# Will this change to a Trainium2 kernel pass its check?

The kernel runs 3 model parts in a row (bertl, mixerl, mpt1b) on the 8 cores of one Trainium2 chip. It is written with Tile and Bass and kept as a source tree under src/, which a build step joins into one file. The check builds it, runs it in the instruction-level simulator with the race detector on, and compares the outputs with a reference. The source before the change passes.

## The change

~~~diff
--- a/src/bertl/attention.py
+++ b/src/bertl/attention.py
@@ -1,55 +1,48 @@
+from itertools import chain
 from src.bertl import inproj, probs, scores
 from src.common.order import run, weave
 from src.common.section import Section
-def _uses(k, s, names, pairs):
-    names = names + [n for n in sorted(k.used, key=str) if isinstance(n, str)]
-    pairs = sorted({*pairs, *(n for n in k.used if not isinstance(n, str))})
-    k.used.clear()
-    for line in (s.pe, s.act, s.dve, s.pool):
-        if line.n:
-            s.ends(line.last(), *(k.a[n] for n in names), *(k.a.pairs[i] for i in pairs))
-def columns_early(k):
+def columns(k):
     nc, a, s = k.nc, k.a, k.s
     out = a.bank(7)[:, :22]
     s.dve.wait(s.pe.mark(nc.tensor.matmul(out, lhsT=a["vecs0"][:], rhs=a["ident"][:22, :22], start=True, stop=True)))
     k.free[7] = s.dve.mark(nc.vector.tensor_copy(out=a["cols0"][:], in_=out))
     s.act.wait(k.free[7])
-QK = ["q0", "q1", "kk", "k0", "k1"]
-def head0(k):
-    with Section(k, "head0") as s:
-        for j in range(3):
-            inproj.flip_tile(k, j)
-        columns_early(k)
-        run(inproj.queries_keys(k, 0, 0))
-        for j in range(3, 5):
-            inproj.flip_tile(k, j)
-        run(inproj.queries_keys(k, 0, 320))
-        _uses(k, s, [f"x{j}" for j in range(5)] + ["xT0", "ident", "wq", "wk", "cols0", "vecs0", "q0", "kk"], range(4))
-def head1(k):
-    with Section(k, "head1") as s:
-        scores.split(k, 0)
-        other = scores.both(k, 0, ((0, 4), (4, 1)))
-        for j in range(5, 8):
-            inproj.flip_tile(k, j, dve=False)
-            run(other, 2)
-        weave(inproj.queries_keys(k, 1, 0), other, 2)
-        for j in range(8, 10):
-            inproj.flip_tile(k, j, dve=False)
-            run(other, 2)
-        weave(inproj.queries_keys(k, 1, 320), other, 2)
-        scores.split(k, 1)
-        run(other)
-        other = scores.both(k, 1, ((0, 1), (1, 4)))
-        for b in range(2):
-            weave(inproj.values(k, b), other, 2)
-        run(other)
-        names = [f"x{j}" for j in range(5, 10)] + ["xT0", "xT1", "ident", "wq", "wk", "wv", "cols0", "v", "bv", "nm", "part"]
-        _uses(k, s, names + QK, range(4))
-def mix(k, chunk):
-    if k.mixing is None:
-        k.mixing = probs.pipeline(k)
-    with Section(k, f"mix{chunk}") as s:
-        while next(k.mixing) < chunk:
+def project(k):
+    flips = lambda tiles, dve: chain(*(inproj.flip_tile(k, j, dve) for j in tiles))
+    run(flips(range(3), True))
+    columns(k)
+    run(inproj.queries_keys(k, 0, 0, dve=True))
+    run(flips((3, 4), True))
+    run(inproj.queries_keys(k, 0, 320, dve=True))
+    other = scores.both(k, 0, ((0, 4), (4, 1)))
+    weave(flips((5, 6, 7), False), other)
+    weave(inproj.queries_keys(k, 1, 0), other)
+    weave(flips((8, 9), False), other)
+    run(other)
+    scores.rows(k)
+    last = inproj.queries_keys(k, 1, 320)
+    run(last, 3)
+    scores.rows(k)
+    run(last)
+    other = scores.both(k, 1, ((0, 1), (1, 4)))
+    weave(inproj.values(k, 0), other)
+    scores.rows(k)
+    weave(inproj.values(k, 1), other, 2)
+    run(other)
+    scores.rows(k)
+def attention(k):
+    a = k.a
+    with Section(k, "attention") as s:
+        project(k)
+        steps = probs.pipeline(k)
+        while next(steps) < 2:
             pass
-        _uses(k, s, [], [])
+        s.ends(s.dve.last(), a["mixA"])
+        run(steps)
+        names = [f"x{j}" for j in range(10)] + [f"p{i}" for i in range(4)]
+        names += ["xT0", "xT1", "ident", "wq", "wk", "wv", "vecs0", "cols0", "q0", "q1", "k0", "k1", "v", "bv", "nm", "part", "ls", "rec"]
+        for line in (s.pe, s.act, s.dve):
+            s.ends(line.last(), *(a[n] for n in names), *a.pairs)
+        s.ends(s.dve.last(), a["mixB"])
 
--- a/src/bertl/inproj.py
+++ b/src/bertl/inproj.py
@@ -21,21 +21,35 @@
             s.act.wait(full)
             k.free[i] = s.act.mark(nc.scalar.copy(out=dst, in_=src))
         k.xt_ready[j].append(k.free[i])
+        yield
 def turn(k):
     k.turns += 1
     return 4 + k.turns % 2
-def queries_keys(k, b, c0):
+def queries_keys(k, b, c0, dve=False):
     nc, a, s = k.nc, k.a, k.s
-    for w, bias, out in (("wq", "b_q", "q0"), ("wk", "b_k", "kk")):
+    cols = slice(b * 640 + c0, b * 640 + c0 + 320)
+    for w, bias, out in (("wq", "b_q", "q"), ("wk", "b_k", "k")):
         i = turn(k)
         bank = a.bank(i)[:, :320]
         s.pe.wait(k.free[i], *(m for j in range(5 if c0 else 3) for m in k.xt_ready[5 * b + j]))
         for n in range(8):
             mm = nc.tensor.matmul(bank, lhsT=a[w][:, n, :], rhs=a[f"xT{b}"][:, n, c0 : c0 + 320], start=n == 0, stop=n == 7)
-        s.act.wait(s.pe.mark(mm))
-        col = a["cols0"][:, COL[bias] : COL[bias] + 1]
-        k.free[i] = s.act.mark(nc.scalar.activation(out=a[out][:, b * 640 + c0 : b * 640 + c0 + 320], in_=bank, func=ACT.Identity, bias=col))
-        k.qk_ready[b] = k.free[i]
+            if n in (2, 5):
+                yield
+        full = s.pe.mark(mm)
+        for h in range(2):
+            hp = slice(64 * h, 64 * h + 64)
+            col = a["cols0"][hp, COL[bias] : COL[bias] + 1]
+            line = s.dve if h and dve else s.act
+            line.wait(full)
+            if h and dve:
+                inst = nc.vector.tensor_scalar(out=a[out + "1"][hp, cols], in0=bank[hp], scalar1=col, scalar2=None, op0=ALU.add)
+            else:
+                inst = nc.scalar.activation(out=a[f"{out}{h}"][hp, cols], in_=bank[hp], func=ACT.Identity, bias=col)
+            k.qk_ready[b, h] = line.mark(inst)
+        if dve:
+            s.pe.wait(k.qk_ready[b, 0])
+        k.free[i] = k.qk_ready[b, 1]
         yield
 def values(k, b):
     nc, a, s = k.nc, k.a, k.s
--- a/src/bertl/plan.py
+++ b/src/bertl/plan.py
@@ -26,9 +26,8 @@
     "wv": (154112, (128, 8, 128), BF, 0, 0),
     "q0": (156160, (128, 1280), BF, 0, 1),
     "q1": (158720, (128, 1280), BF, 0, 1),
-    "kk": (161280, (128, 1280), BF, 0, 1),
-    "k0": (163840, (128, 1280), BF, 0, 1),
-    "k1": (166400, (128, 1280), BF, 0, 1),
+    "k0": (161280, (128, 1280), BF, 0, 1),
+    "k1": (163840, (128, 1280), BF, 0, 1),
     "v": (168960, (128, 10, 256), BF, 0, 1),
     "nm": (174080, (128, 10, 128), BF, 0, 1),
     "mixA": (176640, (128, 8, 96), BF, 0, 1),
--- a/src/bertl/probs.py
+++ b/src/bertl/probs.py
@@ -15,7 +15,6 @@
     s.act.wait(s.pe.mark(mm), k.p_free[slot])
     e = s.act.mark(nc.scalar.activation(out=a[f"p{slot}"][:, :, :w], in_=a.pairs[i][:, :, :w], func=ACT.Exp, scale=0.125))
     k.free[2 * i] = k.free[2 * i + 1] = e
-    k.used |= {f"p{slot}", i, "q0", "q1", "k0", "k1"}
     return e, slot
 def add(k, c, r, e, slot):
     nc, a, s = k.nc, k.a, k.s
@@ -26,17 +25,21 @@
         lhsT = a["v"][:, 5 * b + r, 128 * h : 128 * h + 128]
         mm = nc.tensor.matmul(a.bank(bank + h)[:, :w], lhsT=lhsT, rhs=a[f"p{slot}"][:, h, :w], start=r == 0, stop=r == 4)
     k.p_free[slot] = k.summed = s.pe.mark(mm)
-    k.used |= {f"p{slot}", bank // 2, "v"}
 def divide(k, c):
     nc, a, s = k.nc, k.a, k.s
     _, _, n, group, m0, _ = CHUNKS[c]
     w, bank = n * 128, 4 + 2 * (c % 2)
-    b0, b1, ls, rec = a.bank(bank)[:, :w], a.bank(bank + 1)[:, :w], a["ls"][:64, :w], a["rec"][:, :w]
+    b0, b1, ls, rec = a.bank(bank)[:, :w], a.bank(bank + 1)[:, :w], a["ls"][:, :w], a["rec"][:, :w]
     s.act.wait(k.summed, k.rec_free)
-    s.act.wait(s.act.mark(nc.scalar.activation(out=ls, in_=b0[64:128], func=ACT.Ln)))
-    e = s.act.mark(nc.scalar.activation(out=rec[0:64], in_=ls, func=ACT.Exp, scale=-1.0))
+    m = s.act.mark(nc.scalar.activation(out=ls[0:64], in_=b0[64:128], func=ACT.Ln))
     s.dve.wait(k.summed, k.rec_free)
-    m = s.dve.mark(nc.vector.reciprocal(out=rec[64:128], in_=b1[0:64]))
+    if c < 2:
+        s.act.wait(m)
+        e = s.act.mark(nc.scalar.activation(out=rec[0:64], in_=ls[0:64], func=ACT.Exp, scale=-1.0))
+        m = s.dve.mark(nc.vector.reciprocal(out=rec[64:128], in_=b1[0:64]))
+    else:
+        s.act.wait(s.act.mark(nc.scalar.activation(out=ls[64:128], in_=b1[0:64], func=ACT.Ln)))
+        m = e = s.act.mark(nc.scalar.activation(out=rec, in_=ls, func=ACT.Exp, scale=-1.0))
     view = "p (j s q) -> p j s q"
     out = a["mix" + group][:].rearrange("p s (j q) -> p j s q", q=16)[:, m0 : m0 + n]
     for h, src, wait in ((1, b1, m), (0, b0, e)):
@@ -44,7 +47,6 @@
         s.dve.wait(wait)
         i0, i1 = (x[hp].rearrange(view, s=8, q=16) for x in (src, rec))
         k.free[bank + h] = k.rec_free = s.dve.mark(nc.vector.tensor_tensor(out=out[hp], in0=i0, in1=i1, op=ALU.mult))
-    k.used |= {bank // 2, "ls", "rec", "mix" + group}
 def pipeline(k):
     steps = [(c, r) for c in range(len(CHUNKS)) for r in range(5)]
     made, due, done = [], {}, -1
--- a/src/bertl/scores.py
+++ b/src/bertl/scores.py
@@ -1,22 +1,17 @@
+from src.bertl.inproj import turn
 from src.common.ctx import ALU, AX
-def split(k, b):
-    a, g, s = k.a, k.nc.gpsimd, k.s
-    c = slice(b * 640, (b + 1) * 640)
-    s.pool.wait(k.qk_ready[b])
-    for out, src in ((a["k0"][0:64, c], a["kk"][0:64, c]), (a["k1"][64:128, c], a["kk"][64:128, c]), (a["q1"][:, c], a["q0"][:, c])):
-        k.split_ready[b] = s.pool.mark(g.tensor_copy(out=out, in_=src))
-        s.pool.wait(k.split_ready[b])
 def maxima(k, b, i0, n):
-    nc, a = k.nc, k.a
+    nc, a, s = k.nc, k.a, k.s
     tiles = slice(5 * b + i0, 5 * b + i0 + n)
     keys = b * 640
     for i in range(n + 1):
         for h in range(2):
-            s, hp, bank = k.s, slice(64 * h, 64 * h + 64), a.bank(6 + h)
-            s.pe.wait(k.free[6 + h], k.qk_ready[b])
+            bank = a.bank(6 + h)
+            s.pe.wait(k.free[6 + h], k.qk_ready[b, h])
             for t in range(n) if i == n else (i,):
-                lhsT = a["q0"][hp, (5 * b + i0 + t) * 128 : (5 * b + i0 + t + 1) * 128]
-                out, rhs = (bank, a["kk"][hp, keys : keys + 512]) if i < n else (bank[:, t * 128 : (t + 1) * 128], a["kk"][hp, keys + 512 : keys + 640])
+                lhsT = a[f"q{h}"][:, (5 * b + i0 + t) * 128 : (5 * b + i0 + t + 1) * 128]
+                kh = a[f"k{h}"]
+                out, rhs = (bank, kh[:, keys : keys + 512]) if i < n else (bank[:, t * 128 : (t + 1) * 128], kh[:, keys + 512 : keys + 640])
                 mm = nc.tensor.matmul(out, lhsT=lhsT, rhs=rhs, start=True, stop=True)
             s.dve.wait(s.pe.mark(mm))
             if i < n:
@@ -25,19 +20,21 @@
                 out, src = a["part"][:, tiles, 1 - h, 1], bank[:, : n * 128].rearrange("p (t r) -> p t r", t=n)
             k.free[6 + h] = s.dve.mark(nc.vector.tensor_reduce(out=out, in_=src, axis=AX.X, op=ALU.max))
             yield
-    s = k.s
     s.dve.wait(k.free[6], k.free[7])
     dst = a["nm"][:, tiles, :].rearrange("p t (h z) -> p t h z", h=2)[:, :, :, 0]
     neg = s.dve.mark(nc.vector.tensor_reduce(out=dst, in_=a["part"][:, tiles], axis=AX.X, op=ALU.max, negate=True))
-    s.pe.wait(neg)
+    k.rows_due.append((b, i0, n, neg))
+def rows(k):
+    nc, a, s = k.nc, k.a, k.s
+    b, i0, n, neg = k.rows_due.pop(0)
+    i = turn(k)
+    s.pe.wait(k.free[i], neg)
     for t in range(n):
-        mm = nc.tensor.matmul(a.bank(6)[:, t * 128 : (t + 1) * 128], lhsT=a["nm"][:, 5 * b + i0 + t, :], rhs=a["ident"][:], start=True, stop=True)
-    s.act.wait(s.pe.mark(mm), k.split_ready[b])
+        mm = nc.tensor.matmul(a.bank(i)[:, t * 128 : (t + 1) * 128], lhsT=a["nm"][:, 5 * b + i0 + t, :], rhs=a["ident"][:], start=True, stop=True)
+    s.act.wait(s.pe.mark(mm))
     cols = slice((5 * b + i0) * 128, (5 * b + i0 + n) * 128)
-    nc.scalar.copy(out=a["q0"][64:65, cols], in_=a.bank(6)[64:65, : n * 128])
-    k.free[6] = s.act.mark(nc.scalar.copy(out=a["q1"][0:1, cols], in_=a.bank(6)[0:1, : n * 128]))
-    k.row_ready[b] = k.free[6]
-    yield
+    nc.scalar.copy(out=a["q0"][64:65, cols], in_=a.bank(i)[64:65, : n * 128])
+    k.free[i] = k.row_ready[b] = s.act.mark(nc.scalar.copy(out=a["q1"][0:1, cols], in_=a.bank(i)[0:1, : n * 128]))
 def both(k, b, parts):
     for i0, n in parts:
         yield from maxima(k, b, i0, n)
--- a/src/common/consts.py
+++ b/src/common/consts.py
@@ -8,8 +8,12 @@
         i = s.pool.mark(nc.gpsimd.affine_select(
             out=a["ident"][:], in_=a["ident"][:], compare_op=ALU.not_equal, fill=1.0, base=0, pattern=[[-1, 128]], channel_multiplier=1,
         ))
-        k0, k1 = a["k0"], a["k1"]
-        for ap, value in ((a["nm"][:], 0.0), (a["v"][:], 1.0), (k0[64:128], 0.0), (k1[0:64], 0.0), (k0[64:65], 1.0), (k1[0:1], 1.0)):
+        q0, q1, k0, k1 = (a[n] for n in ("q0", "q1", "k0", "k1"))
+        s.pool.wait(i)
+        for ap, value in (
+            (q0[64:128], 0.0), (q1[0:64], 0.0), (k0[64:128], 0.0), (k1[0:64], 0.0), (k0[64:65], 1.0), (k1[0:1], 1.0),
+            (a["nm"][:], 0.0), (a["v"][:], 1.0),
+        ):
             zeros = s.pool.mark(nc.gpsimd.memset(ap, value))
             s.pool.wait(zeros)
         nc.vector.memset(a["ones"][:], 1.0)
@@ -23,7 +27,7 @@
             for j in range(tiles):
                 m = s.dve.mark(nc.vector.tensor_copy(out=a[name][:, j, 16 * j : 16 * j + 16], in_=a["s16"][:]))
         s.ends(m, *(a[n] for n in ("ident", "ones", "s16", "selA", "selB")))
-        s.ends(zeros, *(a[n] for n in ("nm", "v", "k0", "k1")))
+        s.ends(zeros, q0, q1, k0, k1, a["nm"], a["v"])
 def columns(k, vecs, cols, bank):
     nc, a = k.nc, k.a
     at = a[vecs].shape[0]
--- a/src/common/ctx.py
+++ b/src/common/ctx.py
@@ -12,7 +12,6 @@
         self.free = [None] * 8
         self.turns = self.pair_turn = self.p_turn = self.unit = 0
         self.p_free = [None] * 4
-        self.used = set()
-        self.xt_ready, self.qk_ready, self.v_ready, self.split_ready, self.row_ready = {}, {}, {}, {}, {}
-        self.mixing = self.summed = self.rec_free = None
+        self.xt_ready, self.qk_ready, self.v_ready, self.row_ready, self.rows_due = {}, {}, {}, {}, []
+        self.summed = self.rec_free = None
 
--- a/src/schedule.py
+++ b/src/schedule.py
@@ -1,4 +1,5 @@
-from src.bertl import attention, rows
+from src.bertl import rows
+from src.bertl.attention import attention
 from src.bertl import config as bertl
 from src.bertl import loads as bertl_loads
 from src.bertl import plan as bertl_plan
@@ -51,13 +52,10 @@
 def first_link(k):
     a = k.a
     with Link(k, "attention", 4, [a[n][:] for n in ("recvA", "recvB", "allxA0", "allxA1")]) as link:
-        attention.head0(k)
-        attention.head1(k)
         rows.residual(k)
         rows.biases(k)
-        attention.mix(k, 2)
+        attention(k)
         link.scatter(a["recvA"][:], a["mixA"][:], "R p S t -> S p R t")
-        attention.mix(k, 3)
         k.nc.scalar.preload_act_table_set("gelu_apprx_tanh_and_others")
         link.scatter(a["recvB"][:], a["mixB"][:], "R p S t -> S p R t")
         rows.out_proj(k, "A")
~~~

## Review

The diff merges the head0, head1 and mix sections into one attention section and moves residual and biases before it. This look asks which files src/ holds, so that the section, order and memory code can be found.

~~~text
$ wc -l src/*
    1 src/NAME
   54 src/bertl/attention.py
    6 src/bertl/config.py
   58 src/bertl/inproj.py
   33 src/bertl/loads.py
   61 src/bertl/plan.py
   62 src/bertl/probs.py
  100 src/bertl/rows.py
   43 src/bertl/scores.py
  206 src/build.py
   37 src/common/arena.py
   35 src/common/consts.py
   17 src/common/ctx.py
   21 src/common/exchange.py
   27 src/common/flip.py
   11 src/common/layout.py
   37 src/common/mlp.py
   26 src/common/norms.py
   10 src/common/order.py
   14 src/common/plan.py
   45 src/common/section.py
   35 src/common/stream.py
    9 src/common/warm.py
    6 src/main.py
   45 src/mixerl/channels.py
    6 src/mixerl/config.py
    7 src/mixerl/loads.py
   26 src/mixerl/plan.py
   41 src/mixerl/tokens.py
    3 src/mpt1b/config.py
    6 src/mpt1b/loads.py
   16 src/mpt1b/plan.py
   54 src/mpt1b/rows.py
  156 src/schedule.py
 1314 total
~~~

The listing shows 34 files, with the section code in src/common/section.py of 45 lines. This look asks how Section marks, waits and ends are made, and what ends does with the tiles it is given.

~~~text
$ cat -n src/common/section.py | sed -n '1,45p'
1	class Line:
2	    def __init__(self, section, eng, sem):
3	        self.section, self.eng, self.sem, self.n, self.seen = section, eng, sem, 0, {}
4	    def mark(self, inst):
5	        inst.then_inc(self.sem, 1)
6	        self.n += 1
7	        return self, self.n
8	    def wait(self, *marks):
9	        for m in marks:
10	            if m is not None and m[0].section is self.section and self.seen.get(m[0], 0) < m[1]:
11	                self.eng.wait_ge(m[0].sem, m[1])
12	                self.seen[m[0]] = m[1]
13	    def last(self):
14	        return (self, self.n) if self.n else None
15	class Sems:
16	    def __init__(self, tc):
17	        names = ("pe", "act", "dve", "pool")
18	        self.sets = [{n: tc.alloc_semaphore(f"{n}_{i}") for n in names} for i in range(3)]
19	        self.turn = 0
20	    def take(self):
21	        self.turn += 1
22	        return self.sets[self.turn % len(self.sets)]
23	class Section:
24	    def __init__(self, k, name):
25	        self.k, self.name = k, name
26	    def __enter__(self):
27	        nc, sems = self.k.nc, self.k.sems.take()
28	        self.pe = Line(self, nc.tensor, sems["pe"])
29	        self.act = Line(self, nc.scalar, sems["act"])
30	        self.dve = Line(self, nc.vector, sems["dve"])
31	        self.pool = Line(self, nc.gpsimd, sems["pool"])
32	        self.done = {}
33	        self.k.s = self
34	        self.guard = self.k.tc.tile_critical(name=self.name, done=self.done)
35	        self.guard.__enter__()
36	        return self
37	    def ends(self, mark, *tensors):
38	        if mark[0].section is self:
39	            self.done.setdefault((mark[0].sem, mark[1]), []).extend(t[:] for t in tensors)
40	    def __exit__(self, *exc):
41	        if exc[0] is None:
42	            for line in (self.pe, self.act, self.dve, self.pool):
43	                if line.n:
44	                    self.done.setdefault((line.sem, line.n), [])
45	        return self.guard.__exit__(*exc)
~~~

Section takes one of three semaphore sets in turn, wait skips marks of another section, and ends fills done. Line.wait remembers what each engine has already waited for. The listing shows src/bertl/inproj.py with 58 lines, which the change edits. This look asks how flip_tile, turn, queries_keys and values use the PSUM banks and the k.free marks.

~~~text
$ cat -n src/bertl/inproj.py | sed -n '1,58p'
1	from src.bertl.config import COL
2	from src.common.ctx import ACT, ALU
3	def flip_tile(k, j, dve=True):
4	    nc, a, s = k.nc, k.a, k.s
5	    x, out = a[f"x{j}"], a[f"xT{j // 5}"]
6	    c = slice(j % 5 * 128, (j % 5 + 1) * 128)
7	    k.xt_ready[j] = []
8	    for half in range(2):
9	        i = 2 * (j % 2) + half
10	        bank = a.bank(i)
11	        s.pe.wait(k.free[i])
12	        for n in range(4):
13	            f = 4 * half + n
14	            mm = nc.tensor.matmul(bank[:, n * 128 : (n + 1) * 128], lhsT=x[:, f::8], rhs=a["ident"][:], start=True, stop=True)
15	        full = s.pe.mark(mm)
16	        src, dst = bank.rearrange("p (n t) -> p n t", n=4), out[:, 4 * half : 4 * half + 4, c]
17	        if half and dve:
18	            s.dve.wait(full)
19	            k.free[i] = s.dve.mark(nc.vector.tensor_copy(out=dst, in_=src))
20	        else:
21	            s.act.wait(full)
22	            k.free[i] = s.act.mark(nc.scalar.copy(out=dst, in_=src))
23	        k.xt_ready[j].append(k.free[i])
24	def turn(k):
25	    k.turns += 1
26	    return 4 + k.turns % 2
27	def queries_keys(k, b, c0):
28	    nc, a, s = k.nc, k.a, k.s
29	    for w, bias, out in (("wq", "b_q", "q0"), ("wk", "b_k", "kk")):
30	        i = turn(k)
31	        bank = a.bank(i)[:, :320]
32	        s.pe.wait(k.free[i], *(m for j in range(5 if c0 else 3) for m in k.xt_ready[5 * b + j]))
33	        for n in range(8):
34	            mm = nc.tensor.matmul(bank, lhsT=a[w][:, n, :], rhs=a[f"xT{b}"][:, n, c0 : c0 + 320], start=n == 0, stop=n == 7)
35	        s.act.wait(s.pe.mark(mm))
36	        col = a["cols0"][:, COL[bias] : COL[bias] + 1]
37	        k.free[i] = s.act.mark(nc.scalar.activation(out=a[out][:, b * 640 + c0 : b * 640 + c0 + 320], in_=bank, func=ACT.Identity, bias=col))
38	        k.qk_ready[b] = k.free[i]
39	        yield
40	def values(k, b):
41	    nc, a, s = k.nc, k.a, k.s
42	    for t0, n in ((0, 4), (4, 1)):
43	        i = turn(k)
44	        bank = a.bank(i)
45	        s.pe.wait(k.free[i], *(m for j in range(5) for m in k.xt_ready[5 * b + j]))
46	        for t in range(n):
47	            for f in range(8):
48	                lhsT = a[f"xT{b}"][:, f, (t0 + t) * 128 : (t0 + t + 1) * 128]
49	                mm = nc.tensor.matmul(bank[:, t * 128 : (t + 1) * 128], lhsT=lhsT, rhs=a["wv"][:, f, :], start=f == 0, stop=f == 7)
50	            if t < n - 1:
51	                yield
52	        s.dve.wait(s.pe.mark(mm))
53	        src = bank[:, : n * 128].rearrange("p (t h e) -> p t h e", t=n, h=2)
54	        bias = a["bv"][:].rearrange("p (h e) -> p h e", h=2).unsqueeze(1).broadcast_to([128, n, 2, 64])
55	        dst = a["v"][:, 5 * b + t0 : 5 * b + t0 + n, :].rearrange("p t (x e) -> p t x e", x=4)[:, :, 0:4:3, :]
56	        k.free[i] = s.dve.mark(nc.vector.tensor_tensor(out=dst, in0=src, in1=bias, op=ALU.add))
57	        k.v_ready[b] = k.free[i]
58	        yield
~~~

The inproj lines show flip_tile on banks 0 to 3 and turn on banks 4 and 5, while columns takes bank 7. This look asks how probs.pipeline orders units, chunks and banks.

~~~text
$ cat -n src/bertl/probs.py | sed -n '1,62p'
1	from src.common.ctx import ACT, ALU
2	LAG = 2
3	CHUNKS = ((0, 0, 3, "A", 0, 2), (0, 3, 2, "A", 3, 1), (1, 0, 1, "A", 5, 0), (1, 1, 4, "B", 0, 0))
4	def score(k, c, r):
5	    nc, a, s = k.nc, k.a, k.s
6	    b, t0, n = CHUNKS[c][:3]
7	    w = n * 128
8	    cols = slice((5 * b + t0) * 128, (5 * b + t0 + n) * 128)
9	    keys = slice((5 * b + r) * 128, (5 * b + r + 1) * 128)
10	    i = k.pair_turn = (k.pair_turn + 1) % 2
11	    slot = k.p_turn = (k.p_turn + 1) % 4
12	    s.pe.wait(k.free[2 * i], k.row_ready[b])
13	    for h in range(2):
14	        mm = nc.tensor.matmul(a.pairs[i][:, h, :w], lhsT=a[f"k{h}"][:, keys], rhs=a[f"q{h}"][:, cols], start=True, stop=True)
15	    s.act.wait(s.pe.mark(mm), k.p_free[slot])
16	    e = s.act.mark(nc.scalar.activation(out=a[f"p{slot}"][:, :, :w], in_=a.pairs[i][:, :, :w], func=ACT.Exp, scale=0.125))
17	    k.free[2 * i] = k.free[2 * i + 1] = e
18	    k.used |= {f"p{slot}", i, "q0", "q1", "k0", "k1"}
19	    return e, slot
20	def add(k, c, r, e, slot):
21	    nc, a, s = k.nc, k.a, k.s
22	    b, _, n = CHUNKS[c][:3]
23	    w, bank = n * 128, 4 + 2 * (c % 2)
24	    s.pe.wait(e, k.free[bank], k.free[bank + 1], k.v_ready[b])
25	    for h in range(2):
26	        lhsT = a["v"][:, 5 * b + r, 128 * h : 128 * h + 128]
27	        mm = nc.tensor.matmul(a.bank(bank + h)[:, :w], lhsT=lhsT, rhs=a[f"p{slot}"][:, h, :w], start=r == 0, stop=r == 4)
28	    k.p_free[slot] = k.summed = s.pe.mark(mm)
29	    k.used |= {f"p{slot}", bank // 2, "v"}
30	def divide(k, c):
31	    nc, a, s = k.nc, k.a, k.s
32	    _, _, n, group, m0, _ = CHUNKS[c]
33	    w, bank = n * 128, 4 + 2 * (c % 2)
34	    b0, b1, ls, rec = a.bank(bank)[:, :w], a.bank(bank + 1)[:, :w], a["ls"][:64, :w], a["rec"][:, :w]
35	    s.act.wait(k.summed, k.rec_free)
36	    s.act.wait(s.act.mark(nc.scalar.activation(out=ls, in_=b0[64:128], func=ACT.Ln)))
37	    e = s.act.mark(nc.scalar.activation(out=rec[0:64], in_=ls, func=ACT.Exp, scale=-1.0))
38	    s.dve.wait(k.summed, k.rec_free)
39	    m = s.dve.mark(nc.vector.reciprocal(out=rec[64:128], in_=b1[0:64]))
40	    view = "p (j s q) -> p j s q"
41	    out = a["mix" + group][:].rearrange("p s (j q) -> p j s q", q=16)[:, m0 : m0 + n]
42	    for h, src, wait in ((1, b1, m), (0, b0, e)):
43	        hp = slice(64 * h, 64 * h + 64)
44	        s.dve.wait(wait)
45	        i0, i1 = (x[hp].rearrange(view, s=8, q=16) for x in (src, rec))
46	        k.free[bank + h] = k.rec_free = s.dve.mark(nc.vector.tensor_tensor(out=out[hp], in0=i0, in1=i1, op=ALU.mult))
47	    k.used |= {bank // 2, "ls", "rec", "mix" + group}
48	def pipeline(k):
49	    steps = [(c, r) for c in range(len(CHUNKS)) for r in range(5)]
50	    made, due, done = [], {}, -1
51	    for i in range(len(steps) + LAG):
52	        if i < len(steps):
53	            made.append(score(k, *steps[i]))
54	        if i >= LAG:
55	            c, r = steps[i - LAG]
56	            add(k, c, r, *made[i - LAG])
57	            if r == 4:
58	                due[i + CHUNKS[c][5]] = c
59	        if i in due:
60	            done = due[i]
61	            divide(k, done)
62	        yield done
~~~

The plan fragment in the diff moves k0 onto the old kk bytes and k1 onto the old k0 bytes. This look asks for the whole of src/bertl/plan.py, to see every neighbour of the moved tiles and the lifetimes of each.

~~~text
$ cat -n src/bertl/plan.py | sed -n '1,61p'
1	from src.common.ctx import BF, F32
2	PLAN = {
3	    "part": (4384, (128, 10, 2, 2), F32, 0, 1),
4	    "bv": (4544, (128, 128), BF, 0, 0),
5	    "wo": (34816, (128, 8, 1024), BF, 0, 1),
6	    "hi": (34816, (96, 1024), BF, 2, 3),
7	    "lo": (36864, (96, 1024), BF, 2, 3),
8	    "hidB": (38912, (128, 4, 4, 128), BF, 3, 4),
9	    "wu": (51200, (128, 8, 512), BF, 0, 3),
10	    "wd": (59392, (128, 4, 1024), BF, 0, 4),
11	    "recvA": (86016, (128, 8, 96), BF, 0, 1),
12	    "recvB": (87552, (128, 8, 64), BF, 0, 1),
13	    "y0B": (86016, (64, 1024), BF, 4, 4),
14	    "allxA0": (88576, (128, 8, 8, 48), BF, 0, 2),
15	    "allxA1": (94720, (128, 8, 8, 48), BF, 0, 2),
16	    "allxB": (100864, (128, 8, 8, 64), BF, 1, 3),
17	    "xT0": (129536, (128, 8, 640), BF, 0, 0),
18	    "xT1": (139776, (128, 8, 640), BF, 0, 0),
19	    "s": (133632, (128, 1024), F32, 1, 2),
20	    "t": (137728, (128, 1024), F32, 1, 4),
21	    "s2": (141824, (128, 1024), F32, 1, 4),
22	    "x1TA": (145920, (128, 2, 8, 48), BF, 1, 1),
23	    "t2": (145920, (128, 1024), F32, 2, 4),
24	    "wq": (150016, (128, 8, 128), BF, 0, 0),
25	    "wk": (152064, (128, 8, 128), BF, 0, 0),
26	    "wv": (154112, (128, 8, 128), BF, 0, 0),
27	    "q0": (156160, (128, 1280), BF, 0, 1),
28	    "q1": (158720, (128, 1280), BF, 0, 1),
29	    "kk": (161280, (128, 1280), BF, 0, 1),
30	    "k0": (163840, (128, 1280), BF, 0, 1),
31	    "k1": (166400, (128, 1280), BF, 0, 1),
32	    "v": (168960, (128, 10, 256), BF, 0, 1),
33	    "nm": (174080, (128, 10, 128), BF, 0, 1),
34	    "mixA": (176640, (128, 8, 96), BF, 0, 1),
35	    "mixB": (178176, (128, 8, 64), BF, 0, 1),
36	    "xbA": (183808, (96, 1024), F32, 0, 1),
37	    "xbB": (187904, (64, 1024), F32, 0, 1),
38	    "xoA": (192000, (96, 1024), BF, 0, 0),
39	    "xoB": (194048, (64, 1024), BF, 0, 0),
40	    "nrmB": (192000, (64, 1024), BF, 1, 2),
41	    "nrmA": (196096, (96, 1024), BF, 1, 1),
42	    "r_bab": (198144, (96, 1024), F32, 0, 2),
43	    "x1TB": (202240, (128, 8, 64), BF, 2, 2),
44	    "hidA0": (203264, (128, 4, 3, 128), BF, 2, 2),
45	    "hidA1": (206336, (128, 4, 3, 128), BF, 2, 2),
46	    "y0A": (209408, (96, 1024), BF, 2, 4),
47	}
48	for _i, _n in enumerate(("bo", "ga", "ba", "gm", "bm", "bd")):
49	    PLAN["r_" + _n] = (67584 + 2048 * _i, (96, 1024), BF, 0, 4 if _n in ("gm", "bm") else 2)
50	for _i in range(4):
51	    PLAN[f"p{_i}"] = (109056 + 2048 * _i, (128, 2, 512), BF, 1, 1)
52	PLAN["ls"] = (117248, (128, 512), F32, 1, 1)
53	PLAN["rec"] = (119296, (128, 512), F32, 1, 1)
54	for _j in range(10):
55	    PLAN[f"x{_j}"] = (109056 + 2048 * _j, (128, 1024), BF, 0, 0)
56	for _j in range(6):
57	    PLAN[f"part{_j}"] = (109056 + 2048 * _j, (128, 1024), BF, 2, 3)
58	    PLAN[f"rp{_j}"] = (121344 + 2048 * _j, (128, 1024), BF, 1, 3)
59	for _j in range(4):
60	    PLAN[f"part{6 + _j}"] = (43008 + 2048 * _j, (128, 1024), BF, 3, 4)
61	    PLAN[f"rp{6 + _j}"] = (100864 + 2048 * _j, (128, 1024), BF, 4, 4)
~~~

Hazards so far: DVE reads cols0 in the changed queries_keys after its own copy, waiting for PE. Others: x0 to x5 bytes reused as p, ls and rec, banks 0 to 7 inside one section, mixA released midway, section semaphores. What do the docs say about tile_critical, done and same-engine order?

~~~text
$ grep -rnE 'tile_critical|same engine|same-engine|in order|in-order|pipelin|race detect' docs
(library or docs, not printed)
~~~

The grep pointed to docs/trainium-docs/engines/02-vector-engine.md near lines 313 to 355 for same-engine reads and held instructions. This look asks what rule holds for a VectorE scalar operand written by an earlier VectorE op with no semaphore wait between.

~~~text
$ cat -n docs/trainium-docs/engines/02-vector-engine.md | sed -n '311,368p'
(library or docs, not printed)
~~~

Line 325 of that page reports two kinds of unwaited VectorE read of the previous op's output that came out stale on trn2 under the default ordering mode; by the model from line 333 on, a held op starts only once all earlier VectorE ops are done. The open question is whether the detector counts this DVE read without a wait as a race, or counts a held op as ordered. What does docs/trainium-docs/programming-models say of races and done?

~~~text
$ grep -rnE 'race detector|tile_critical|done=|\bheld\b' docs/trainium-docs/programming-models
(library or docs, not printed)
~~~

The grep pointed to 02-tile.md lines 118 to 160 for critical sections, where Tile puts no wait between two instructions of one body. This look asks how done tensors, left-out tensors, entry waits and semaphore counts are treated.

~~~text
$ cat -n docs/trainium-docs/programming-models/02-tile.md | sed -n '116,164p'
(library or docs, not printed)
~~~

Lines 118 to 164 of 02-tile.md say that Tile puts no wait between two instructions of one body and that a listed tensor counts as finished once every done value that lists it is reached. Still open is how the detector judges a DVE read of what DVE wrote before, with no wait between. This look asks which pages of docs hold rules on read after write or unwaited pairs.

~~~text
$ grep -rnE 'read-after-write|unwaited|same-engine|\bRAW\b|own engine|one engine' docs
(library or docs, not printed)
~~~

The grep over docs/ pointed to 04-gpsimd-engine.md line 145 and to 02-vector-engine.md line 325. This look asks what the Pool page says of two unwaited operations on one engine and of the race detector's verdict on them.

~~~text
$ cat -n docs/trainium-docs/engines/04-gpsimd-engine.md | sed -n '136,150p'
(library or docs, not printed)
~~~

04-gpsimd-engine.md lines 139 to 145 say the detector reports an unwaited Pool pair in which the second instruction reads partitions that another Q7 core of the Pool engine wrote in the first. DVE writes cols0 in columns and reads it in the changed queries_keys; whether other code waits in between has to be compared. Does src/common/norms.py wait on DVE's own marks before DVE reads its own results?

~~~text
$ cat -n src/common/norms.py | sed -n '1,26p'
1	from src.common.ctx import ALU, I32
2	NEG_GUESS = float(0x5F3759DF - (1 << 22) - (1 << 31))
3	def half_stats(k, ln, h, src, *after):
4	    s = k.s
5	    s.dve.wait(*after)
6	    return s.dve.mark(k.nc.vector.bn_stats(out=ln[: src.shape[0], 6 * h : 6 * h + 6], in_=src))
7	def rstd(k, ln, rows, eps, *after):
8	    s, v = k.s, k.nc.vector
9	    mean, var, half, t, y = (ln[:rows, i : i + 1] for i in range(12, 17))
10	    s.dve.wait(*after)
11	    s.dve.wait(s.dve.mark(v.bn_aggr(out=ln[:rows, 12:14], in_=ln[:rows, 0:12].rearrange("p (c s) -> p c s", s=6))))
12	    s.dve.wait(s.dve.mark(v.tensor_scalar(out=half, in0=var, scalar1=0.5, scalar2=eps / 2, op0=ALU.mult, op1=ALU.add)))
13	    m = s.dve.mark(v.tensor_scalar(out=y.bitcast(I32), in0=half.bitcast(I32), scalar1=-0.5, scalar2=NEG_GUESS, op0=ALU.mult, op1=ALU.add))
14	    for _ in range(3):
15	        s.dve.wait(m)
16	        s.dve.wait(s.dve.mark(v.tensor_scalar(out=t, in0=y, scalar1=y, scalar2=half, op0=ALU.mult, op1=ALU.mult)))
17	        m = s.dve.mark(v.scalar_tensor_tensor(out=y, in0=t, scalar=-1.5, in1=y, op0=ALU.add, op1=ALU.mult))
18	    return mean, y, m
19	def center(k, line, out, src, mean, r, *after):
20	    line.wait(*after)
21	    return line.mark(line.eng.tensor_scalar(out=out, in0=src, scalar1=mean, scalar2=r, op0=ALU.subtract, op1=ALU.mult))
22	def affine(k, line, out, t, src, mean, r, gain, bias, *after):
23	    line.wait(*after)
24	    m = line.mark(line.eng.scalar_tensor_tensor(out=t, in0=src, scalar=mean, in1=gain, op0=ALU.subtract, op1=ALU.mult))
25	    line.wait(m)
26	    return line.mark(line.eng.scalar_tensor_tensor(out=out, in0=t, scalar=r, in1=bias, op0=ALU.mult, op1=ALU.add))
~~~

norms.py lines 11 to 16 wait on DVE's own marks before dependent DVE reads. Whether the detector takes a held VectorE op as ordered for such a read stays open. Does the unwaited DVE read of cols0 come out as a data race?

## Verdict

1. The change puts attention into one section and lets DVE add the head 1 bias in queries_keys(k, 0, c0, dve=True), reading cols0 as scalar1.
2. Before, ACT read cols0 in queries_keys (inproj.py 36-37), after s.act.wait(k.free[7]) in columns_early; DVE wrote cols0 there.
3. Now columns still makes ACT alone wait for k.free[7]. DVE order: three flip copies (marks 1 to 3), the cols0 copy (mark 4), then the first tensor_scalar, which waits for full from PE. That PE group waited for xt_ready of tiles 0 to 2, so for DVE marks up to 3; nothing carries mark 4 to DVE. 02-tile.md line 118 says Tile puts no wait between two instructions of one body, and 02-vector-engine.md line 325 reports a similar case measured stale on trn2 under the default ordering mode: a [P,1] statistic from tensor_reduce that the DVE op directly behind it read, with no semaphore in between, for its scalar operand.
4. The second bank is covered: PE first waits for qk_ready[0, 0] on ACT, which waited for mark 4.
5. Closed: banks 0 to 3 by k.free and, from the flips to the scores, row_ready; 4 and 5 by k.free and, with dve=True, the PE wait for qk_ready[b, 0]; 6 and 7 by k.free. p, ls and rec over x0 to x5 follow PE marks. plan.py offsets of k0 and k1 end at 166400, below v. mixA is released by its last DVE mark.
6. Open: by the model in 02-vector-engine.md lines 333-340 the first tensor_scalar is held until earlier VectorE ops are done, since its output starts in another quadrant than that of the cols0 copy, and whether the detector credits that was not shown. Weighed likely not credited: a data race on cols0.

Forecast: data race.

## The check

~~~text
tile_stack_bertl_mixerl_mpt1b.py: 32 modules, 1147 lines
E   concourse.bass_interp.WorkerRaceCondition: Worker process crashed during simulation: 1 (exit code 1), 2 (exit code 1), 3 (exit code 1), 4 (exit code 1), 5 (exit code 1), 6 (exit code 1), 7 (exit code 1), 8 (exit code 1)
E   Worker 1 raised bass_rust.RaceCondition: Single-core race (core 0)
E   READ(timed_kernel/cols0_464) without proper synchronization with prior op WRITE(timed_kernel/cols0_464) which is DVE instruction #18, but this READ is only synchronized with DVE instructions through #17.
E   Prior Instruction I-465 : DVE TensorCopy wait:S[pe_2]>=1 out=[dt.float32@timed_kernel/cols0_464_set:[[22, 128], [1, 22]]] in=[dt.float32@pair3_set+512:[[1024, 128], [1, 22]]]  update:S[dve_2]++1 layer=timed_kernel
E   Current Instruction I-482 : DVE TensorScalarPtr wait:S[pool_1]>=10 out=[dt.bfloat16@timed_kernel/q1_185_set+81920:[[1280, 64], [1, 320]]] in=[dt.float32@pair2_set+66048:[[1024, 64], [1, 320]], dt.float32@timed_kernel/cols0_464_set+1408:[[22, 64], [1, 1]]] op0=AluOpType.add reverse0=False op1=AluOpType.bypass reverse1=False apply_transpose=False is_tensor_scalar_addr=False is_scalar_tensor_tensor=False is_tensor_tensor_scan=False negate_second_output=False  update:S[dve_2]++1 layer=timed_kernel
E   Prior WRITE AP: PhysicalAccessPattern(ap=[[22, 128], [1, 22]], offset=0, dtype=dt.float32, dynamic_ap_info=None, memref='timed_kernel/cols0_464', memsetref='timed_kernel/cols0_464_set', shape_register=None, bass_ap=None)
E   Current READ AP: PhysicalAccessPattern(ap=[[22, 64], [1, 1]], offset=1408, dtype=dt.float32, dynamic_ap_info=None, memref='timed_kernel/cols0_464', memsetref='timed_kernel/cols0_464_set', shape_register=None, bass_ap=None)
E   Shadow view of prior WRITE:108
E   Shadow view of current READ:135
E   Prior Instruction Traceback:
E     File "test_sim_stack_bertl_mixerl_mpt1b.py", line 1161, in test_tile_stack_bertl_mixerl_mpt1b
E       _rtest()
E     File "test_sim_stack_bertl_mixerl_mpt1b.py", line 867, in test_tile_stack_bertl_mixerl_mpt1b
E       _ret = tile_stack_bertl_mixerl_mpt1b_kernel(tc, ins, outs)
E     File "src/main.py:6, in tile_stack_bertl_mixerl_mpt1b_kernel
E       schedule__run(tc, ins, outs)
E     File "src/schedule.py:37, in schedule__run
E       schedule__first_link(k)
E     File "src/schedule.py:57, in schedule__first_link
E       bertl_attention__attention(k)
E     File "src/bertl/attention.py:37, in bertl_attention__attention
E       bertl_attention__project(k)
E     File "src/bertl/attention.py:14, in bertl_attention__project
E       bertl_attention__columns(k)
E     File "src/bertl/attention.py:9, in bertl_attention__columns
E       k.free[7] = s.dve.mark(nc.vector.tensor_copy(out=a["cols0"][:], in_=out))
E   Current Instruction Traceback:
E     File "test_sim_stack_bertl_mixerl_mpt1b.py", line 1161, in test_tile_stack_bertl_mixerl_mpt1b
E       _rtest()
E     File "test_sim_stack_bertl_mixerl_mpt1b.py", line 867, in test_tile_stack_bertl_mixerl_mpt1b
E       _ret = tile_stack_bertl_mixerl_mpt1b_kernel(tc, ins, outs)
E     File "src/main.py:6, in tile_stack_bertl_mixerl_mpt1b_kernel
E       schedule__run(tc, ins, outs)
E     File "src/schedule.py:37, in schedule__run
E       schedule__first_link(k)
E     File "src/schedule.py:57, in schedule__first_link
E       bertl_attention__attention(k)
E     File "src/bertl/attention.py:37, in bertl_attention__attention
E       bertl_attention__project(k)
E     File "src/bertl/attention.py:15, in bertl_attention__project
...
E     File "src/bertl/inproj.py:46, in bertl_inproj__queries_keys
E       inst = nc.vector.tensor_scalar(out=a[out + "1"][hp, cols], in0=bank[hp], scalar1=col, scalar2=None, op0=common_ctx__ALU.add)
E   caused by RuntimeError: in instruction I-482: OpDebugInfo(OpDebugInfoData { op_name: None, tensorizer_id: None, filename: Some("tile_stack_bertl_mixerl_mpt1b.py"), lineno: Some(130), bass_funcname: Some("bertl_inproj__queries_keys"), kernel_name: Some("test_tile_stack_bertl_mixerl_mpt1b:timed_kernel"), 
E   (The other workers' errors are in this exception's `raised`, and on stderr.)
1 failed
~~~

## Finding the cause

The check answered that the unwaited read of cols0 is a data race: the DVE read in queries_keys knows DVE instructions only through #17, and the cols0 write is #18. Does one DVE wait on k.free[7] in columns cure this report, and does the rest of the kernel then pass?

The message names I-465, the DVE tensor_copy into cols0 at src/bertl/attention.py line 9, and I-482, the DVE tensor_scalar at src/bertl/inproj.py line 46, which reads a column of cols0 as its scalar. The write is DVE instruction #18 and the read is synchronized through #17. In columns, k.free[7] holds the mark of the copy, and ACT waits for it, while DVE does not. The first queries_keys group on PE waited for the flips of tiles 0 to 2, whose DVE marks lie before that copy, so the PE mark full cannot carry it to DVE. The change set this off by moving the head 1 bias to DVE with dve=True. Before, ACT read cols0 in queries_keys, and the ACT wait was sufficient there.

~~~diff
--- a/src/bertl/attention.py
+++ b/src/bertl/attention.py
@@ -8,6 +8,7 @@
     s.dve.wait(s.pe.mark(nc.tensor.matmul(out, lhsT=a["vecs0"][:], rhs=a["ident"][:22, :22], start=True, stop=True)))
     k.free[7] = s.dve.mark(nc.vector.tensor_copy(out=a["cols0"][:], in_=out))
     s.act.wait(k.free[7])
+    s.dve.wait(k.free[7])
 def project(k):
     flips = lambda tiles, dve: chain(*(inproj.flip_tile(k, j, dve) for j in tiles))
     run(flips(range(3), True))
~~~

The DVE wait for the mark of the cols0 copy orders the first tensor_scalar after it, so the report on cols0 should disappear. The other banks, tiles and row copies looked ordered by their marks, so the check likely passes with the DVE bias kept.

~~~text
tile_stack_bertl_mixerl_mpt1b.py: 32 modules, 1148 lines
Relative error of output 0 in the simulator: 3.112e-03
Relative error of output 1 in the simulator: 4.527e-03
Relative error of output 2 in the simulator: 5.284e-03
1 passed
~~~

## Why

In src/bertl/attention.py, columns lets DVE copy part of a PSUM bank into cols0 and keeps the copy's mark in k.free[7]; the changed code makes ACT wait for it, but not DVE. In src/bertl/inproj.py the change gives DVE the head 1 bias for batch 0, and its first tensor_scalar reads cols0 after waiting for a PE mark. The matmuls behind that mark had waited for the flips of tiles 0 to 2, whose DVE marks precede the copy. The detector reported the read as synchronized through DVE instruction #17, the write being #18. Adding s.dve.wait(k.free[7]) in columns, the sole edit, made the check pass.

In these versions, the reads of cols0 in queries_keys held where each reading engine had waited for the copy's mark, and the version failed in which DVE, itself the writer, first read it without that wait.

Read before the verdict: src/common/section.py:1-45, src/bertl/inproj.py:1-58, src/bertl/probs.py:1-62, src/bertl/plan.py:1-61, docs/trainium-docs/engines/02-vector-engine.md:311-368, docs/trainium-docs/programming-models/02-tile.md:116-164, docs/trainium-docs/engines/04-gpsimd-engine.md:136-150, src/common/norms.py:1-26.
